# Will this change to a Trainium2 kernel pass its check?

The kernel runs 3 model parts in a row (bertb, ebf, cerebras) on the 8 cores of one Trainium2 chip. It is written with Tile and Bass and kept as a source tree under src/, which a build step joins into one file. The check builds it, runs it in the instruction-level simulator with the race detector on, and compares the outputs with a reference. The source before the change passes.

## The change

~~~diff
--- a/src/bertb/attend.py
+++ b/src/bertb/attend.py
@@ -1,6 +1,7 @@
 from src.bertb import project
-from src.bertb.config import SEG0, T
+from src.bertb.config import LOC, SEG0, T
 from src.bertb.project import windows
+from src.common import exchange
 from src.common.types import ACT, ALU, AX
 CHUNKS = (("a", 0, 256), ("a", 256, 512), ("a", 768, 512), ("b", 256, 480), ("b", 0, 256))
 N_KEY = T // 128
@@ -30,9 +31,9 @@
     nc, att = k.nc, k.s.att
     m, g = units(c)[u][1], unit0(c) + u
     nc.vector.wait_ge(att["mx"], 2 * g + 2)
-    if g >= 4:
-        nc.vector.wait_ge(att["rw"], g - 3)
-    nc.vector.tensor_reduce(k.t["nm"][0:m, g % 4 : g % 4 + 1], k.t["pm"][0:m, 2 * g % 8 : 2 * g % 8 + 2], AX.X, ALU.max, negate=True).then_inc(att["nm"], 1)
+    if g >= 8:
+        nc.vector.wait_ge(att["rw"], g - 7)
+    nc.vector.tensor_reduce(k.t["nm"][0:m, g % 8 : g % 8 + 1], k.t["pm"][0:m, 2 * g % 8 : 2 * g % 8 + 2], AX.X, ALU.max, negate=True).then_inc(att["nm"], 1)
 def turn(k, c, u):
     nc, att = k.nc, k.s.att
     m, g = units(c)[u][1], unit0(c) + u
@@ -40,7 +41,7 @@
     if u == 0 and c >= 2:
         nc.tensor.wait_ge(att["mv"], c - 1)
     row = k.arena.bank(mix_bank(c), 1, m, 128 * u, row0=64)
-    nc.tensor.matmul(row, k.t["nm"][0:m, g % 4 : g % 4 + 1], k.t["ident"][0:m, 0:m], start=True, stop=True).then_inc(att["rw"], 1)
+    nc.tensor.matmul(row, k.t["nm"][0:m, g % 8 : g % 8 + 1], k.t["ident"][0:m, 0:m], start=True, stop=True).then_inc(att["rw"], 1)
 def row_copy(k, c):
     head, q0, nq = CHUNKS[c]
     k.nc.scalar.wait_ge(k.s.att["rw"], unit0(c + 1))
@@ -101,11 +102,16 @@
             by = lambda ap: ap.rearrange("p (g r q) -> p g r q", g=3, r=8)
         op = nc.vector.tensor_tensor(out, by(num), by(t["kept"][:, half, 0:nq]), ALU.mult)
     op.then_inc(att["mv"], 1)
+HALVES = [(c, u, half) for c in range(len(CHUNKS)) for u in range(len(units(c))) for half in range(2)]
+EARLY = 8
+def step(j):
+    return (j - EARLY) * 27 // 20 if j < 28 else 2 * j - 28
 def ahead(c, i):
-    u = len(units(c))
-    if i < 8:
-        return [(score, c, j // 2, j % 2) for j in range(2 * u) if 8 * j // (2 * u) == i]
-    return [(turn, c, j) for j in range(u) if (j == u - 1) == (i == 9)]
+    out = [(score, *HALVES[j]) for j in range(EARLY, len(HALVES)) if step(j) == N_KEY * c + i]
+    if i >= 8 and c + 1 < len(CHUNKS):
+        u = len(units(c + 1))
+        out += [(turn, c + 1, j) for j in range(u) if (j == u - 1) == (i == 9)]
+    return out
 def run(k, item):
     item[0](k, *item[1:])
     if item[0] is score and item[3] == 1:
@@ -119,14 +125,15 @@
     nc.scalar.wait_ge(s.pe, n.pe)
     nc.vector.wait_ge(s.pe, n.pe)
     nc.vector.memset(k.t["mixa"][:, T:], 0.0)
-    for u in range(2):
-        run(k, (score, 0, u, 0))
-        run(k, (score, 0, u, 1))
-        project.values(k, n, u)
+    for c in range(3):
+        for half in HALVES[2 * c : 2 * c + 2]:
+            run(k, (score, *half))
+        project.values(k, n, c)
     turn(k, 0, 0)
     turn(k, 0, 1)
     row_copy(k, 0)
-    project.values(k, n, 2)
+    for half in HALVES[6:EARLY]:
+        run(k, (score, *half))
     nc.tensor.wait_ge(s.act, n.act + 3)
     n = n._replace(pe=n.pe + 3, act=n.act + 3)
     for c in range(len(CHUNKS)):
@@ -137,7 +144,7 @@
             if i == 1 and c:
                 inverse(k, n, c - 1)
                 mix(k, n, c - 1)
-            for item in ahead(c + 1, i) if c + 1 < len(CHUNKS) else ():
+            for item in ahead(c, i):
                 run(k, item)
             product(k, c, i)
             if i + 2 < N_KEY:
@@ -147,7 +154,7 @@
     inverse(k, n, c)
     mix(k, n, c)
     return n._replace(act=n.act + 2 * len(CHUNKS), dve=n.dve + 4)
-def windows_of_a(k, n):
+def send_a(k, n):
     nc, s, t = k.nc, k.s, k.t
     nc.gpsimd.wait_ge(s.att["mv"], 3)
     nc.gpsimd.wait_ge(s.pool, n.pool)
@@ -155,5 +162,13 @@
     nc.gpsimd.tensor_copy(send[:, :, 0:64], t["mixa"][:, 0:SEG0].rearrange("p (r q) -> p r q", r=8)).then_inc(s.pool, 1)
     segs = windows(t["mixa"], SEG0 - 4, 40).rearrange("p (g r) q -> p g r q", g=3)
     nc.gpsimd.tensor_copy(send[:, :, 64:].rearrange("p r (g q) -> p g r q", g=3), segs).then_inc(s.pool, 1)
+    nc.gpsimd.wait_ge(s.pool, n.pool + 2)
+    scatter(k, slice(0, 64), "mix0a")
     return n._replace(pool=n.pool + 2)
+def send_b(k):
+    k.nc.gpsimd.wait_ge(k.s.att["mv"], len(CHUNKS))
+    scatter(k, slice(64, 128), "mix0b")
+def scatter(k, rows, sem):
+    t = k.t
+    exchange.scatter(k, t["recv"][rows, :, 0:LOC], t["send"][rows].rearrange("p r q -> p (r q)"), sem, "R p (S f) -> S p R f")
 
--- a/src/bertb/config.py
+++ b/src/bertb/config.py
@@ -10,6 +10,7 @@
 SEG0 = 512
 LOC = 64 + SEGS * WIN
 TILES = ((0, 64), (64, 120))
+WIDE = 64 + 128
 HALF = LOC // 2
 EPS = 1e-5
 
--- a/src/bertb/ffn.py
+++ b/src/bertb/ffn.py
@@ -1,11 +1,16 @@
-from src.bertb.config import D, EPS, LOC, TILES
+from src.bertb.config import D, EPS, LOC, TILES, WIDE
 from src.bertb.plan import B_DOWN, B_O
 from src.common import norm, stream, transpose
 from src.common.types import ACT, ALU
 from src.common.vec import column
 ORDER = (1, 0)
+COLS = {0: slice(0, 64), 1: slice(64, WIDE)}
 def pair(k, bank, m):
     return k.arena.bank(bank, m, 1024).rearrange("p (b x) -> p b x", b=2)[:, :, 0:384]
+def pads(k, n):
+    for name in ("recv", "x1T", "hidT"):
+        k.nc.gpsimd.memset(k.t[name][:, :, LOC:], 0.0).then_inc(k.s.pool, 1)
+    return n._replace(pool=n.pool + 3)
 def halves(ap):
     return ap.rearrange("p (b x) -> p b x", b=2)
 def project(k, n):
@@ -15,20 +20,22 @@
     nc.tensor.wait_ge(s.first["rows0"], 32)
     nc.tensor.wait_ge(s.att["mx"], 2 * 16)
     for i in ORDER:
-        m = TILES[i][1]
+        m = (64, 128)[i]
         for b in range(2):
             ps = pair(k, 2 * i, m)[:, b]
-            nc.tensor.matmul(ps, t["ident"][0:m, 0:m], t["own"][0:m, i, 384 * b : 384 * b + 384], start=True, stop=False)
+            nc.tensor.matmul(ps, t["ident"][0 : TILES[i][1], 0:m], t["own"][0 : TILES[i][1], i, 384 * b : 384 * b + 384], start=True, stop=False)
             nc.tensor.matmul(ps, t["ones"][0:1, 0:m], t["rows0"][0:1, B_O + 384 * b : B_O + 384 * b + 384], start=False, stop=False)
     for w in wo:
         stream.arrived(nc.tensor, s, w)
-    nc.tensor.wait_ge(s.rx["mix0"], 16)
+    nc.tensor.wait_ge(s.rx["mix0a"], 16)
+    nc.tensor.wait_ge(s.rx["mix0b"], 16)
+    nc.tensor.wait_ge(s.pool, n.pool)
     for i in ORDER:
-        first, m = TILES[i]
+        m = (64, 128)[i]
         for r in range(8):
             for b in range(2):
                 op = nc.tensor.matmul(
-                    pair(k, 2 * i, m)[:, b], t["recv"][:, r, first : first + m], wo[r % 2].tensor[:, r // 2, 384 * b : 384 * b + 384], start=False, stop=r == 7
+                    pair(k, 2 * i, m)[:, b], t["recv"][:, r, COLS[i]], wo[r % 2].tensor[:, r // 2, 384 * b : 384 * b + 384], start=False, stop=r == 7
                 )
         op.then_inc(s.pe, 1)
     return n._replace(pe=n.pe + 2)
@@ -66,21 +73,21 @@
             nc.tensor.wait_ge(s.act, n.act + h - 3)
         ps = k.arena.bank(h % 4, 128, LOC)
         for c in range(6):
-            op = nc.tensor.matmul(ps, w.tensor[:, c, 128 * (h % 6) : 128 * (h % 6) + 128], t["x1T"][:, c, :], start=c == 0, stop=c == 5)
+            op = nc.tensor.matmul(ps, w.tensor[:, c, 128 * (h % 6) : 128 * (h % 6) + 128], t["x1T"][:, c, 0:LOC], start=c == 0, stop=c == 5)
         op.then_inc(s.pe, 1)
         nc.scalar.wait_ge(s.pe, n.pe + h + 1)
         bias = t["vec"][:, column("bertb_b_up") + h : column("bertb_b_up") + h + 1]
-        nc.scalar.activation(out=t["hidT"][:, h, :], in_=ps, func=ACT.Gelu_apprx_tanh, bias=bias).then_inc(s.act, 1)
+        nc.scalar.activation(out=t["hidT"][:, h, 0:LOC], in_=ps, func=ACT.Gelu_apprx_tanh, bias=bias).then_inc(s.act, 1)
     return n._replace(pe=n.pe + 24, act=n.act + 24)
 def down(k, n):
     nc, s, t = k.nc, k.s, k.t
     for i in ORDER:
-        first, m = TILES[i]
+        m = (64, 128)[i]
         for b in range(2):
             ps = pair(k, 4 + 2 * i, m)[:, b]
             nc.tensor.matmul(ps, t["ones"][0:1, 0:m], t["rows0"][0:1, B_DOWN + 384 * b : B_DOWN + 384 * b + 384], start=True, stop=False)
             for c in range(3):
-                x1 = t["x1T"][:, 3 * b + c, first : first + m]
+                x1 = t["x1T"][:, 3 * b + c, COLS[i]]
                 nc.tensor.matmul(ps[:, 128 * c : 128 * c + 128], x1, t["ident"][:], start=False, stop=False)
     for h in range(24):
         w = k.u[f"bertb_down{h // 6}"]
@@ -88,10 +95,10 @@
             stream.arrived(nc.tensor, s, w)
         nc.tensor.wait_ge(s.act, n.act + h + 1)
         for i in ORDER:
-            first, m = TILES[i]
+            m = (64, 128)[i]
             for b in range(2):
                 op = nc.tensor.matmul(
-                    pair(k, 4 + 2 * i, m)[:, b], t["hidT"][:, h, first : first + m], w.tensor[:, h % 6, 384 * b : 384 * b + 384], start=False, stop=h == 23
+                    pair(k, 4 + 2 * i, m)[:, b], t["hidT"][:, h, COLS[i]], w.tensor[:, h % 6, 384 * b : 384 * b + 384], start=False, stop=h == 23
                 )
             if h == 23 or (h % 6 == 5 and i == ORDER[1]):
                 op.then_inc(s.pe, 1)
--- a/src/bertb/plan.py
+++ b/src/bertb/plan.py
@@ -1,5 +1,5 @@
 from concourse import bass
-from src.bertb.config import D, HALF, LOC, T
+from src.bertb.config import D, HALF, LOC, T, WIDE
 from src.common import arena as A
 from src.common.stream import Unit, by_chunks
 from src.common.types import BF16, F32
@@ -15,8 +15,8 @@
         ("qbn", [64, PAD], BF16, 50016),
         ("qb", [128, 8 * HALF], BF16, 52608),
         ("vab", [128, 10, 2, 128], BF16, 54080),
-        ("recv", [128, 8, LOC], BF16, 59200),
-        ("rows0", [1, 2112], BF16, 62144),
+        ("recv", [128, 8, WIDE], BF16, 59200),
+        ("rows0", [1, 2112], BF16, 62272),
         ("own", [120, 2, D], BF16, 67136),
         ("gm_bm", [120, 2, D], BF16, 70208),
         ("pm", [128, 8], F32, 73280),
@@ -32,9 +32,9 @@
     ]
     ffn = [
         ("zhat", [120, 2, D], BF16, 15360),
-        ("x1T", [128, 6, LOC], BF16, 18432),
-        ("hidT", [128, 24, LOC], BF16, 20640),
-        ("tmp", [120, 2, D], F32, 29472),
+        ("x1T", [128, 6, WIDE], BF16, 18432),
+        ("hidT", [128, 24, WIDE], BF16, 20736),
+        ("tmp", [120, 2, D], F32, 29952),
     ]
     return A.table(arena, A.WORK, A.END, first + over_xs + ffn)
 PE_PROJECT, PE_VEC, PE_ATTEND, PE_OUT, PE_NORM, PE_UP, PE_DOWN, PE_END = 0, 16, 19, 22, 24, 28, 52, 57
--- a/src/cerebras/plan.py
+++ b/src/cerebras/plan.py
@@ -24,7 +24,7 @@
             ("qb_raw", [128, T], BF16, 12448),
             ("qb2", [128, 128], BF16, 12960),
             ("vc", [128, 2, T], BF16, 13216),
-            ("mask", [128, 3, T], BF16, 28320),
+            ("mask", [128, 3, T], BF16, 28448),
             ("prob2", [128, 3, T], BF16, 14240),
             ("prob2T", [128, 3, 2, 128], BF16, 15776),
             ("mix_own", [128, 384], BF16, 17312),
--- a/src/common/consts.py
+++ b/src/common/consts.py
@@ -6,7 +6,7 @@
         arena, A.CONST, A.DIAG,
         [
             ("ident", [128, 128], BF16, 0),
-            ("flip", [128, 120], BF16, 256),
+            ("flip", [128, 128], BF16, 256),
             ("ones", [128, 512], BF16, 512),
             ("vec", [128, 384], F32, 1536),
             ("vec_rows", [128, 3, 128], BF16, 3072),
@@ -26,7 +26,7 @@
     nc.gpsimd.memset(t["ident"][:], 0.0).then_inc(s.pool, 1)
     nc.gpsimd.memset(t["flip"][:], 0.0).then_inc(s.pool, 1)
     nc.gpsimd.wait_ge(s.pool, n.pool + 2)
-    for name, base, step, width in (("ident", 0, -1, 128), ("flip", -119, 1, 120)):
+    for name, base, step, width in (("ident", 0, -1, 128), ("flip", -119, 1, 128)):
         nc.gpsimd.affine_select(
             out=t[name][:], in_=t[name][:], compare_op=ALU.not_equal, fill=1.0, base=base, pattern=[[step, width]], channel_multiplier=1
         ).then_inc(s.pool, 1)
--- a/src/common/sems.py
+++ b/src/common/sems.py
@@ -13,7 +13,7 @@
     sent: object
     done: object
 ATT = ("sc", "mx", "nm", "rw", "rc", "st", "ex", "av", "mv")
-RX = ("mix0", "key0", "key1", "val0", "val1", "hand", "seg2", "mix2a", "mix2b", "row2a", "row2b", "sum2a", "sum2b", "out0", "out1", "out2a", "out2b")
+RX = ("mix0a", "mix0b", "key0", "key1", "val0", "val1", "hand", "seg2", "mix2a", "mix2b", "row2a", "row2b", "sum2a", "sum2b", "out0", "out1", "out2a", "out2b")
 FIRST = ("pid", "wk", "wq", "wv", "x0", "x1", "x2", "x3", "x4", "vec", "row", "rows0", "xpad", "own", "bcast", "pbpad", "row1", "row2", "vec2", "xs2", "ebf_bias0", "ebf_bias1")
 def alloc(tc):
     new = tc.alloc_semaphore
--- a/src/ebf/attend.py
+++ b/src/ebf/attend.py
@@ -13,7 +13,7 @@
         stream.arrived(nc.tensor, s, bias)
     if h >= 2:
         nc.tensor.wait_ge(att["ex"], ATT["ex"] + h - 1)
-    ps = k.arena.bank(2 * (h % 2), LOC, 768)
+    ps = k.arena.bank(2 * (h % 2), 128, 768)
     for g in range(3):
         window = bias.tensor[:, h % 6, 256 * g : 256 * g + 256].rearrange("p (r a i) -> p a r i", r=8, a=2)
         op = accumulate(nc, ps[:, 256 * g : 256 * g + 256], [(t["flip"][0:LOC, :], window)], start=g != 1, stop=False)
@@ -26,7 +26,7 @@
         op = accumulate(nc, ps[:, 256 * g : 256 * g + 256], [(rows_of(t["qT"], h)[:, h // 2, :], keys)], start=False, stop=g != 0)
     op.then_inc(att["sc"], 1)
     nc.vector.wait_ge(att["sc"], ATT["sc"] + h + 1)
-    nc.vector.tensor_reduce(t["max_sum"][:, h : h + 1], ps, AX.X, ALU.max, negate=True).then_inc(att["nm"], 1)
+    nc.vector.tensor_reduce(t["max_sum"][:, h : h + 1], ps[0:LOC], AX.X, ALU.max, negate=True).then_inc(att["nm"], 1)
 def exponential(k, n, h):
     nc, att, t = k.nc, k.s.att, k.t
     nc.scalar.wait_ge(att["nm"], ATT["nm"] + h + 1)
--- a/src/ebf/hand.py
+++ b/src/ebf/hand.py
@@ -4,7 +4,7 @@
 def emit(k, n):
     nc, s, t = k.nc, k.s, k.t
     m, x = 32, t["y1"][0:32, :]
-    nc.gpsimd.wait_ge(s.tx, 80)
+    nc.gpsimd.wait_ge(s.tx, 96)
     nc.gpsimd.wait_ge(s.dve, n.dve)
     nc.gpsimd.wait_ge(s.act, n.act)
     exchange.gather(k, k.dram["y1_all"][:, :], x, "seg2", "R p f -> S (R p) f")
--- a/src/ebf/merge.py
+++ b/src/ebf/merge.py
@@ -43,22 +43,23 @@
     nc.tensor.wait_ge(s.dve, n.dve)
     nc.tensor.wait_ge(s.act, n.act)
     for b in range(2):
-        ps = pair(k.arena, 4, OWN)[:, b]
+        ps = pair(k.arena, 4, 128)[:, b]
         part = slice(384 * b, 384 * b + 384)
         accumulate(nc, ps, [(t["sel"][:], t["y0"][0:LOC, 1, part])], stop=False)
-        accumulate(nc, ps, [(t["ones"][0:1, 0:OWN], t["rows1"][0:1, B_MERGE + 384 * b : B_MERGE + 384 * b + 384])], start=False, stop=False)
+        accumulate(nc, ps, [(t["ones"][0:1, 0:128], t["rows1"][0:1, B_MERGE + 384 * b : B_MERGE + 384 * b + 384])], start=False, stop=False)
     for g in range(3):
         for c in range(4 * g, 4 * g + 4):
             x = t["pairT"][:, c, :].rearrange("p (g q) -> p g q", g=3)
             op = accumulate(nc, k.arena.bank(g, 128, OWN, OWN * (c % 4)), [(t["dg3"][:, c, j, :], x[:, :, j : j + 32]) for j in range(3)])
         op.then_inc(s.pe, 1)
-        out = t["mT"][:, 4 * g : 4 * g + 4, :].rearrange("p c q -> p (c q)")
+        out = t["mT"][:, 4 * g : 4 * g + 4, 0:OWN]
         if g % 2:
             nc.scalar.wait_ge(s.pe, n.pe + g + 1)
-            nc.scalar.copy(out, k.arena.bank(g, 128, 4 * OWN)).then_inc(s.act, 1)
+            nc.scalar.copy(out, k.arena.bank(g, 128, 4 * OWN).rearrange("p (c q) -> p c q", c=4)).then_inc(s.act, 1)
         else:
             nc.vector.wait_ge(s.pe, n.pe + g + 1)
-            nc.vector.tensor_copy(out, k.arena.bank(g, 128, 4 * OWN)).then_inc(s.dve, 1)
+            nc.vector.tensor_copy(out, k.arena.bank(g, 128, 4 * OWN).rearrange("p (c q) -> p c q", c=4)).then_inc(s.dve, 1)
+    nc.tensor.wait_ge(s.pool, n.pool)
     for i in range(2):
         stream.arrived(nc.tensor, s, k.u[f"ebf_merge{i}"])
     for c in range(12):
@@ -66,7 +67,7 @@
             nc.tensor.wait_ge(s.act if c == 4 else s.dve, n.act + 1 if c == 4 else n.dve + 1 + c // 8)
         w = k.u[f"ebf_merge{c // 6}"].tensor[:, c % 6]
         for b in range(2):
-            op = accumulate(nc, pair(k.arena, 4, OWN)[:, b], [(t["mT"][:, c, :], w[:, 384 * b : 384 * b + 384])], start=False, stop=c == 11)
+            op = accumulate(nc, pair(k.arena, 4, 128)[:, b], [(t["mT"][:, c, :], w[:, 384 * b : 384 * b + 384])], start=False, stop=c == 11)
     op.then_inc(s.pe, 1)
     return n._replace(pe=n.pe + 4, dve=n.dve + 2, act=n.act + 1)
 
--- a/src/ebf/mlp.py
+++ b/src/ebf/mlp.py
@@ -35,22 +35,22 @@
         ps = k.arena.bank(h % 4, 128, OWN)
         accumulate(nc, ps, [(w.tensor[:, c, 128 * (h % 6) : 128 * (h % 6) + 128], t["h2T"][:, c, :]) for c in range(6)]).then_inc(s.pe, 1)
         nc.scalar.wait_ge(s.pe, n.pe + h + 1)
-        nc.scalar.activation(out=t["hid1T"][:, h, :], in_=ps, func=ACT.Silu, bias=bias[h]).then_inc(s.act, 1)
+        nc.scalar.activation(out=t["hid1T"][:, h, 0:OWN], in_=ps, func=ACT.Silu, bias=bias[h]).then_inc(s.act, 1)
     return n._replace(pe=n.pe + 12, act=n.act + 12)
 def down(k, n):
     nc, s, t = k.nc, k.s, k.t
     for b in range(2):
-        ps = pair(k.arena, 6, OWN)[:, b]
+        ps = pair(k.arena, 6, 128)[:, b]
         part = slice(384 * b, 384 * b + 384)
-        accumulate(nc, ps, [(t["ident"][0:OWN, 0:OWN], t["x2"][:, part])], stop=False)
-        accumulate(nc, ps, [(t["ones"][0:1, 0:OWN], t["rows1"][0:1, B_DOWN + 384 * b : B_DOWN + 384 * b + 384])], start=False, stop=False)
+        accumulate(nc, ps, [(t["ident"][0:OWN, :], t["x2"][:, part])], stop=False)
+        accumulate(nc, ps, [(t["ones"][0:1, 0:128], t["rows1"][0:1, B_DOWN + 384 * b : B_DOWN + 384 * b + 384])], start=False, stop=False)
     for h in range(12):
         w = k.u[f"ebf_down{h // 6}"]
         if h % 6 == 0:
             stream.arrived(nc.tensor, s, w)
         nc.tensor.wait_ge(s.act, n.act + h + 1)
         for b in range(2):
-            op = accumulate(nc, pair(k.arena, 6, OWN)[:, b], [(t["hid1T"][:, h, :], w.tensor[:, h % 6, 384 * b : 384 * b + 384])], start=False, stop=h == 11)
+            op = accumulate(nc, pair(k.arena, 6, 128)[:, b], [(t["hid1T"][:, h, :], w.tensor[:, h % 6, 384 * b : 384 * b + 384])], start=False, stop=h == 11)
     op.then_inc(s.pe, 1)
     n = n._replace(pe=n.pe + 12, act=n.act + 12)
     nc.vector.wait_ge(s.pe, n.pe + 1)
--- a/src/ebf/plan.py
+++ b/src/ebf/plan.py
@@ -36,7 +36,7 @@
             ("diag_g", [LOC, LOC], F32, 27840),
             ("gated", [128, 12, MID], BF16, 22112),
             ("pairT", [128, 12, MID], BF16, 24576),
-            ("mT", [128, 12, OWN], BF16, 15392),
+            ("mT", [128, 12, 128], BF16, 15392),
             ("ones_f", [128, 128], F32, 27328),
             ("prob", [128, 2, D], BF16, 29344),
             ("probT", [128, 2, 6, 128], BF16, 32416),
@@ -47,16 +47,16 @@
             ("hgT", [128, 6, LOC], BF16, 57056),
             ("key_own", [128, 6, OWN], BF16, 58496),
             ("value_own", [OWN, D], BF16, 59648),
-            ("qT", [128, 6, LOC], BF16, 61184),
+            ("qT", [128, 6, 128], BF16, 61184),
             ("x2", [OWN, D], BF16, 65792),
             ("xhat2", [OWN, D], BF16, 67328),
             ("h2T", [128, 6, OWN], BF16, 68864),
-            ("hid1T", [128, 12, OWN], BF16, 70016),
+            ("hid1T", [128, 12, 128], BF16, 18464),
             ("y1", [OWN, D], BF16, 61184),
             ("hand_all", [128, 8, 6, 32], BF16, 62720),
-            ("max_sum", [LOC, 24], F32, 27232),
-            ("sel", [LOC, OWN], BF16, 27040),
-            ("ha_own", [128, 6, OWN], BF16, 68864),
+            ("max_sum", [LOC, 24], F32, 28320),
+            ("sel", [LOC, 128], BF16, 27040),
+            ("ha_own", [128, 6, 128], BF16, 68672),
             ("xhat3", [32, D], BF16, 54080),
             ("hand_own", [128, 6, 32], BF16, 58496),
         ],
--- a/src/ebf/project.py
+++ b/src/ebf/project.py
@@ -29,12 +29,13 @@
     w = k.u["ebf_v"]
     stream.arrived(nc.tensor, s, w)
     nc.tensor.wait_ge(s.first["row1"], 48)
-    nc.vector.tensor_copy(t["ha_own"][:].rearrange("p c (g q) -> p c g q", g=3), t["haT"][:].rearrange("p c (g q) -> p c g q", g=3)[:, :, :, 4:36]).then_inc(s.dve, 1)
+    nc.vector.tensor_copy(t["ha_own"][:, :, 0:OWN].rearrange("p c (g q) -> p c g q", g=3), t["haT"][:].rearrange("p c (g q) -> p c g q", g=3)[:, :, :, 4:36]).then_inc(s.dve, 1)
     nc.tensor.wait_ge(s.dve, n.dve + 1)
+    nc.tensor.wait_ge(s.pool, n.pool)
     for b in range(2):
-        ps = pair(k.arena, 6, OWN)[:, b]
+        ps = pair(k.arena, 6, 128)[:, b]
         part = slice(384 * b, 384 * b + 384)
-        accumulate(nc, ps, [(t["ones"][0:1, 0:OWN], t["rows1"][0:1, B_V + 384 * b : B_V + 384 * b + 384])], stop=False)
+        accumulate(nc, ps, [(t["ones"][0:1, 0:128], t["rows1"][0:1, B_V + 384 * b : B_V + 384 * b + 384])], stop=False)
         accumulate(nc, ps, [(t["ha_own"][:, c, :], w.tensor[:, c, part]) for c in range(6)], start=False).then_inc(s.pe, 1)
     nc.vector.wait_ge(s.pe, n.pe + 1)
     nc.vector.tensor_copy(t["value_own"][:, 0:384], pair(k.arena, 6, OWN)[:, 0]).then_inc(s.dve, 1)
@@ -43,7 +44,7 @@
     return n._replace(pe=n.pe + 2, dve=n.dve + 2, act=n.act + 1)
 def send(k, n):
     nc, s, t = k.nc, k.s, k.t
-    nc.gpsimd.wait_ge(s.tx, 16)
+    nc.gpsimd.wait_ge(s.tx, 32)
     for i in range(2):
         nc.gpsimd.wait_ge(s.dve, n.dve - 3 + i)
         nc.gpsimd.wait_ge(s.act, n.act - 3 + 2 * i)
@@ -66,6 +67,6 @@
         ps = k.arena.bank(6 + m % 2, 128, LOC)
         accumulate(nc, ps, [(w.tensor[:, c, 128 * m : 128 * m + 128], t["haT"][:, c, :]) for c in range(6)]).then_inc(s.pe, 1)
         nc.scalar.wait_ge(s.pe, n.pe + m + 1)
-        nc.scalar.activation(out=t["qT"][:, m, :], in_=ps, func=ACT.Identity, bias=bias[m], scale=0.125).then_inc(s.act, 1)
+        nc.scalar.activation(out=t["qT"][:, m, 0:LOC], in_=ps, func=ACT.Identity, bias=bias[m], scale=0.125).then_inc(s.act, 1)
     return n._replace(pe=n.pe + 6, act=n.act + 6)
 
--- a/src/ebf/taps.py
+++ b/src/ebf/taps.py
@@ -1,6 +1,6 @@
 from src.common.types import ALU
 from src.common.vec import column
-from src.ebf.config import LOC, own
+from src.ebf.config import LOC, OWN, own
 def gate(k, n):
     k.nc.gpsimd.wait_ge(k.s.dve, n.dve)
     k.nc.gpsimd.wait_ge(k.s.pool, n.pool)
@@ -16,7 +16,15 @@
     return n._replace(pool=n.pool + 13)
 def select(k, n):
     k.nc.gpsimd.memset(k.t["ones_f"][:], 1.0).then_inc(k.s.pool, 1)
-    k.nc.gpsimd.tensor_copy(k.t["sel"][:].rearrange("p (g q) -> p g q", g=3), own(k.t["ident"][0:LOC, 0:LOC])).then_inc(k.s.pool, 1)
+    for name, first in (("sel", OWN), ("ha_own", OWN), ("qT", LOC)):
+        k.nc.gpsimd.memset(k.t[name][..., first:], 0.0).then_inc(k.s.pool, 1)
+    k.nc.gpsimd.wait_ge(k.s.pool, n.pool + 4)
+    k.nc.gpsimd.tensor_copy(k.t["sel"][:, 0:OWN].rearrange("p (g q) -> p g q", g=3), own(k.t["ident"][0:LOC, 0:LOC])).then_inc(k.s.pool, 1)
+    return n._replace(pool=n.pool + 5)
+def late_pads(k, n):
+    k.nc.gpsimd.wait_ge(k.s.dve, n.dve)
+    for name in ("mT", "hid1T"):
+        k.nc.gpsimd.memset(k.t[name][:, :, OWN:], 0.0).then_inc(k.s.pool, 1)
     return n._replace(pool=n.pool + 2)
 def diagonals(k, out, first, taps):
     t, shape = k.t, [128, taps, 128]
--- a/src/schedule.py
+++ b/src/schedule.py
@@ -55,10 +55,9 @@
     n = vec.transpose(nc, s, n, k.arena, t["vec_rows"], t["ident"], t["vec"], 0)
     n = taps.gate(k, n)
     n = attend.emit(k, n)
-    n = attend.windows_of_a(k, n)
-    nc.gpsimd.wait_ge(s.att["mv"], len(attend.CHUNKS))
-    nc.gpsimd.wait_ge(s.pool, n.pool)
-    exchange.scatter(k, t["recv"][:], t["send"][:].rearrange("p r q -> p (r q)"), "mix0", "R p (S f) -> S p R f")
+    n = attend.send_a(k, n)
+    attend.send_b(k)
+    n = ffn.pads(k, n)
     n = taps.merge(k, n)
     n = ffn.project(k, n)
     nc.sync.wait_ge(s.pe, n.pe)
@@ -79,6 +78,7 @@
     output.send(k, n)
     n = gate.up(k, n)
     n = gate.scale(k, n)
+    n = taps.late_pads(k, n)
     n = ebf_project.queries(k, n)
     n = ebf_attend.emit(k, n)
     k.nc.sync.wait_ge(k.s.dve, n.dve)
@@ -110,7 +110,7 @@
         cer_output.send(k, n, i)
     for i in range(2):
         exchange.collect(k, "out2" + "ab"[i], 1)
-    exchange.leave(k, 13, output.SENDS + ebf_output.SENDS + 2)
+    exchange.leave(k, 14, output.SENDS + ebf_output.SENDS + 2)
 def store(tc, outs, dram, t):
     nc = tc.nc
     with tc.If(nc.partition_id() == 0):
~~~

## Review

No result stands before this one. The change touches bertb attention order, the exchange in two halves, padded tiles and their offsets, and wait counts in ebf. In src/schedule.py, in which order are the stages emitted, and which counters does each stage carry into the next one?

~~~text
$ cat -n src/schedule.py | sed -n '1,80p'
1	from contextlib import ExitStack
2	from src.bertb import attend, ffn, load, output, project
3	from src.bertb import plan as bertb_plan
4	from src.cerebras import attend as cer_attend
5	from src.cerebras import load as cer_load
6	from src.cerebras import mlp as cer_mlp
7	from src.cerebras import out as cer_out
8	from src.cerebras import output as cer_output
9	from src.cerebras import plan as cer_plan
10	from src.cerebras import project as cer_project
11	from src.common import arena as A
12	from src.common import consts, exchange, sems, stream, vec
13	from src.common.kernel import Kernel
14	from src.common.types import BF16, Counts
15	from src.ebf import attend as ebf_attend
16	from src.ebf import gate, hand, merge, mlp, norm_in, taps
17	from src.ebf import load as ebf_load
18	from src.ebf import output as ebf_output
19	from src.ebf import plan as ebf_plan
20	from src.ebf import project as ebf_project
21	def run(tc, ins, outs):
22	    nc = tc.nc
23	    with ExitStack() as stack:
24	        arena = A.Arena(nc, stack)
25	        t = consts.tensors(arena) | bertb_plan.tensors(arena) | ebf_plan.tensors(arena) | cer_plan.tensors(arena)
26	        shapes = {"y0": [1280, 768], "y1": [768, 768], "y1_all": [256, 768], "xpad": [264, 768], "pbpad": [12, ebf_plan.PB]}
27	        dram = {name: nc.dram_tensor(f"{name}_rows", shape, BF16) for name, shape in shapes.items()}
28	        pid = nc.sync.partition_id()
29	        units = stream.place(arena, bertb_plan.units(ins) + ebf_plan.units(ins, dram["pbpad"], pid) + cer_plan.units(ins, pid))
30	        k = Kernel(nc, sems.alloc(tc), t, units, arena, ins, dram)
31	        done = {(k.s.done, 1): [dram["y0"][:]], (k.s.done, 2): [dram["y1"][:]], (k.s.done, 3): [t["y2_all0"][:]]}
32	        rest = [x[:] for name, x in t.items() if name != "y2_all0"] + [u.tensor[:] for u in units.values()]
33	        done[k.s.done, 4] = rest + [arena.psum[:]] + [dram[x][:] for x in ("y1_all", "xpad", "pbpad")]
34	        with tc.tile_critical(name="stack", done=done):
35	            n = bertb(k, pid)
36	            n = ebf(k, n, pid)
37	            cerebras(k, n, pid)
38	        store(tc, outs, dram, t)
39	def bertb(k, pid):
40	    nc, s, t = k.nc, k.s, k.t
41	    n = Counts()
42	    consts.load_id(nc, s, t)
43	    load.first_act(k)
44	    load.first_sync(k)
45	    n = consts.emit(nc, s, n, t)
46	    load.rows_sync(k)
47	    load.own_sync(k, pid)
48	    vec.load(nc, s, k.ins, t["vec_rows"])
49	    cer_load.columns(k, pid)
50	    ebf_load.position_bias(k)
51	    stream.load(nc, s, [u for u in k.u.values() if u.after <= bertb_plan.PE_OUT])
52	    n = project.frames(k, n)
53	    n = project.emit(k, n)
54	    n = project.half_of_b(k, n)
55	    n = vec.transpose(nc, s, n, k.arena, t["vec_rows"], t["ident"], t["vec"], 0)
56	    n = taps.gate(k, n)
57	    n = attend.emit(k, n)
58	    n = attend.windows_of_a(k, n)
59	    nc.gpsimd.wait_ge(s.att["mv"], len(attend.CHUNKS))
60	    nc.gpsimd.wait_ge(s.pool, n.pool)
61	    exchange.scatter(k, t["recv"][:], t["send"][:].rearrange("p r q -> p (r q)"), "mix0", "R p (S f) -> S p R f")
62	    n = taps.merge(k, n)
63	    n = ffn.project(k, n)
64	    nc.sync.wait_ge(s.pe, n.pe)
65	    ebf_load.rows(k)
66	    stream.load(nc, s, [u for u in k.u.values() if bertb_plan.PE_OUT < u.after <= ebf_plan.PE_ATTEND])
67	    n = ffn.norm_a(k, n)
68	    before_up = n
69	    ffn.up(k, n)
70	    n = ffn.down(k, before_up)
71	    n = ffn.norm_m(k, n, 1, bertb_plan.PE_END - 1)
72	    return taps.select(k, n)
73	def ebf(k, n, pid):
74	    n = norm_in.emit(k, n)
75	    n = ebf_project.keys(k, n)
76	    n = ebf_project.values(k, n)
77	    ebf_project.send(k, n)
78	    n = ffn.norm_m(k, n, 0, bertb_plan.PE_END)
79	    output.send(k, n)
80	    n = gate.up(k, n)
~~~

In src/ebf/plan.py, where does each ebf tile lie, and which tiles stand next to the enlarged mT, qT, sel, ha_own and the moved hid1T and max_sum?

~~~text
$ cat -n src/ebf/plan.py | sed -n '1,80p'
1	from concourse import bass
2	from src.bertb import plan as before
3	from src.common import arena as A
4	from src.common.stream import Unit, by_chunks
5	from src.common.types import BF16, F32
6	from src.ebf.config import D, LOC, MID, OWN
7	PE_NORM = before.PE_END
8	PE_KEYS = PE_NORM + 2
9	PE_VALUES = PE_KEYS + 6
10	PE_GATE = PE_VALUES + 2
11	PE_QUERIES = PE_GATE + 27
12	PE_ATTEND = PE_QUERIES + 6
13	PE_PROJECT = PE_ATTEND + 7
14	PE_MERGE = PE_PROJECT + 8
15	PE_NORM_M = PE_MERGE + 4
16	PE_UP = PE_NORM_M + 2
17	PE_DOWN = PE_UP + 12
18	PE_HAND = PE_DOWN + 1
19	PE_END = PE_HAND + 1
20	B_V, B_MERGE, B_DOWN = 0, 768, 1536
21	PB = 1552
22	def tensors(arena):
23	    diagonals = A.table(arena, A.DIAG, A.WORK, [("dg7", [128, 12, 7, 128], BF16, 0), ("dg3", [128, 12, 3, 128], BF16, 21504)])
24	    return diagonals | A.table(
25	        arena, A.WORK, A.END,
26	        [
27	            ("rows1", [1, 2304], BF16, 0),
28	            ("mixn", [128, D], BF16, 4608),
29	            ("mixT1", [128, 6, LOC], BF16, 6144),
30	            ("aT", [128, 12, LOC], BF16, 9632),
31	            ("uT", [128, 12, LOC], BF16, 12512),
32	            ("cT", [128, 12, LOC], BF16, 15392),
33	            ("sq", [128, 12, LOC], BF16, 18272),
34	            ("mean_g", [128, LOC], F32, 21152),
35	            ("var_g", [LOC, 2], F32, 21632),
36	            ("diag_g", [LOC, LOC], F32, 27840),
37	            ("gated", [128, 12, MID], BF16, 22112),
38	            ("pairT", [128, 12, MID], BF16, 24576),
39	            ("mT", [128, 12, OWN], BF16, 15392),
40	            ("ones_f", [128, 128], F32, 27328),
41	            ("prob", [128, 2, D], BF16, 29344),
42	            ("probT", [128, 2, 6, 128], BF16, 32416),
43	            ("key_all", [128, 8, 6, OWN], BF16, 35648),
44	            ("value_all", [128, 6, D], BF16, 44864),
45	            ("xhat", [LOC, D], BF16, 54080),
46	            ("haT", [128, 6, LOC], BF16, 55616),
47	            ("hgT", [128, 6, LOC], BF16, 57056),
48	            ("key_own", [128, 6, OWN], BF16, 58496),
49	            ("value_own", [OWN, D], BF16, 59648),
50	            ("qT", [128, 6, LOC], BF16, 61184),
51	            ("x2", [OWN, D], BF16, 65792),
52	            ("xhat2", [OWN, D], BF16, 67328),
53	            ("h2T", [128, 6, OWN], BF16, 68864),
54	            ("hid1T", [128, 12, OWN], BF16, 70016),
55	            ("y1", [OWN, D], BF16, 61184),
56	            ("hand_all", [128, 8, 6, 32], BF16, 62720),
57	            ("max_sum", [LOC, 24], F32, 27232),
58	            ("sel", [LOC, OWN], BF16, 27040),
59	            ("ha_own", [128, 6, OWN], BF16, 68864),
60	            ("xhat3", [32, D], BF16, 54080),
61	            ("hand_own", [128, 6, 32], BF16, 58496),
62	        ],
63	    )
64	def units(ins, pbpad, pid):
65	    w = lambda name, c0, c1: ins[f"ebf_w_{name}"][:, c0:c1].rearrange("(k p) n -> p k n", p=128)
66	    rows = lambda name, r0, r1: ins[f"ebf_w_{name}"][r0:r1, :].rearrange("(k p) n -> p k n", p=128)
67	    out = [
68	        Unit("ebf_k", [128, 6, D], by_chunks(w("k", 0, D), 3), PE_VALUES),
69	        Unit("ebf_v", [128, 6, D], by_chunks(w("v", 0, D), 3), PE_GATE),
70	    ]
71	    for b, done in ((2, 6), (3, 12), (0, 19), (1, 26)):
72	        out.append(Unit(f"ebf_in{b}", [128, 6, D], by_chunks(w("in", D * b, D * b + D), 3), PE_GATE + done))
73	    out.append(Unit("ebf_q", [128, 6, D], by_chunks(w("q", 0, D), 3), PE_ATTEND))
74	    for b in range(2):
75	        window = lambda q: bass.AP(pbpad, pid * -32 + (736 - 256 * (2 - q) + 6 * b * PB), [[1, 40], [PB, 6], [1, D]])
76	        parts = [(slice(40 * q, 40 * q + 40), window(q)) for q in range(3)]
77	        out.append(Unit(f"ebf_bias{b}", [LOC, 6, D], parts[0:2], PE_ATTEND + 2 + 4 * b, parts[2]))
78	    for b in range(2):
79	        out.append(Unit(f"ebf_out{b}", [128, 6, D], by_chunks(rows("out", D * b, D * b + D), 3), PE_PROJECT))
80	    out.append(Unit("ebf_o", [128, 6, D], by_chunks(w("o", 0, D), 3), PE_MERGE))
~~~

In src/bertb/plan.py, where do the bertb tiles lie, and do the wider recv, x1T and hidT still end before their neighbours?

~~~text
$ cat -n src/bertb/plan.py | sed -n '1,57p'
1	from concourse import bass
2	from src.bertb.config import D, HALF, LOC, T
3	from src.common import arena as A
4	from src.common.stream import Unit, by_chunks
5	from src.common.types import BF16, F32
6	PAD = T + 8
7	def tensors(arena):
8	    first = [
9	        ("xs", [128, 10, D], BF16, 0),
10	        ("xT", [128, 6, PAD], BF16, 15360),
11	        ("wkqv", [128, 3, 6, 192], BF16, 30816),
12	        ("ka", [128, T], BF16, 42336),
13	        ("kb", [128, T], BF16, 44896),
14	        ("qa", [128, T], BF16, 47456),
15	        ("qbn", [64, PAD], BF16, 50016),
16	        ("qb", [128, 8 * HALF], BF16, 52608),
17	        ("vab", [128, 10, 2, 128], BF16, 54080),
18	        ("recv", [128, 8, LOC], BF16, 59200),
19	        ("rows0", [1, 2112], BF16, 62144),
20	        ("own", [120, 2, D], BF16, 67136),
21	        ("gm_bm", [120, 2, D], BF16, 70208),
22	        ("pm", [128, 8], F32, 73280),
23	        ("nm", [128, 16], BF16, 73312),
24	        ("y0", [120, 2, D], BF16, 73568),
25	    ]
26	    over_xs = [
27	        ("pt", [128, 4, 512], BF16, 0),
28	        ("mixa", [64, PAD], BF16, 4096),
29	        ("send", [128, 8, LOC], BF16, 6688),
30	        ("rinv", [64, 512], F32, 9632),
31	        ("kept", [64, 2, 480], F32, 11680),
32	    ]
33	    ffn = [
34	        ("zhat", [120, 2, D], BF16, 15360),
35	        ("x1T", [128, 6, LOC], BF16, 18432),
36	        ("hidT", [128, 24, LOC], BF16, 20640),
37	        ("tmp", [120, 2, D], F32, 29472),
38	    ]
39	    return A.table(arena, A.WORK, A.END, first + over_xs + ffn)
40	PE_PROJECT, PE_VEC, PE_ATTEND, PE_OUT, PE_NORM, PE_UP, PE_DOWN, PE_END = 0, 16, 19, 22, 24, 28, 52, 57
41	ATT = {"sc": 32, "mx": 32, "nm": 16, "rw": 16, "rc": 5, "st": 50, "ex": 50, "av": 50, "mv": 5}
42	B_KQV, B_O, B_DOWN = 0, 576, 1344
43	def units(ins):
44	    wo, up, down = ins["bertb_w_o"], ins["bertb_w_up"], ins["bertb_w_down"]
45	    lo, hi = slice(0, 64), slice(64, 128)
46	    out = []
47	    for h in range(2):
48	        a = bass.AP(wo, 128 * h * D, [[D, 64], [192 * D, 4], [1, D]])
49	        b = bass.AP(wo, 64 * D, [[D, 64], [192 * D, 4], [1, D]])
50	        out.append(Unit(f"bertb_wo{h}", [128, 4, D], [(lo, a), (hi, b)], PE_NORM))
51	    for b in range(4):
52	        src = up[:, 768 * b : 768 * b + 768].rearrange("(k p) n -> p k n", p=128)
53	        out.append(Unit(f"bertb_up{b}", [128, 6, 768], by_chunks(src, 3), PE_UP + 6 * b + 6))
54	    for b in range(4):
55	        src = down[768 * b : 768 * b + 768, :].rearrange("(k p) n -> p k n", p=128)
56	        out.append(Unit(f"bertb_down{b}", [128, 6, D], by_chunks(src, 3), PE_DOWN + b + 1 + b // 3))
57	    return out
~~~

src/bertb/plan.py showed tmp at 29472, 6144 bytes, so ending 35616; at 29952 it ends at 36096, past key_all at 35648 in src/ebf/plan.py. Hazards named: tmp against key_all, hid1T on sq and mean_g, mT on cT, pad writes on hidT, tx counts. src/schedule.py lines 57 to 72 showed that the scatter was one gpsimd transfer after all five chunks. In src/common/exchange.py, which memory and semaphores do scatter, gather, collect and leave touch, and does a remote core write directly into recv or key_all?

~~~text
$ cat -n src/common/exchange.py | sed -n '1,29p'
1	from concourse import replica_groups as groups
2	N_CORE = 8
3	ARRIVED = 16
4	def scatter(k, out, in_, sem, pattern):
5	    k.nc.gpsimd.remote_dma_broadcast_einops(out, in_, remote_sem=k.s.rx[sem], local_sem=k.s.tx, rearrange=pattern)
6	def gather(k, out, in_, sem, pattern, **sizes):
7	    k.nc.gpsimd.remote_dma_broadcast_einops(out, in_, remote_sem=k.s.rx[sem], local_sem=k.s.tx, repeat=pattern, sizes=sizes or None)
8	def arms(k):
9	    for arm in k.nc.gpsimd.switch_core_id(n=128):
10	        rank = arm.logical % N_CORE
11	        phys = groups.logical_to_physical_core_id(arm.logical - rank)
12	        to = type(arm.pa).from_phys(phys)
13	        mask = groups.get_dma_mask_from_physical(arm.pa.phys, phys)
14	        def send(out, in_, sem):
15	            k.nc.gpsimd.remote_dma(
16	                out_ap=out, in_ap=in_, remote_sem=k.s.rx[sem], local_sem=k.s.sent, pid=to.pnc, routing_id=to.rid, dma_engine_mask=mask
17	            )
18	        yield rank, send
19	def collect(k, sem, count):
20	    for arm in k.nc.gpsimd.switch_core_id(n=128):
21	        if arm.logical % N_CORE == 0:
22	            k.nc.gpsimd.wait_ge(k.s.rx[sem], count * sum(engines(r) for r in range(N_CORE)))
23	    k.nc.gpsimd.nop().then_inc(k.s.done, 1)
24	def leave(k, broadcasts, sends):
25	    for arm in k.nc.gpsimd.switch_core_id(n=128):
26	        k.nc.gpsimd.wait_ge(k.s.sent, engines(arm.logical % N_CORE) * sends)
27	    k.nc.gpsimd.wait_ge(k.s.tx, ARRIVED * broadcasts)
28	def engines(rank):
29	    return 16 if rank < 4 else 8
~~~

src/common/exchange.py lines 4 to 7 showed that scatter and gather are broadcast DMAs that raise the receiver's rx and the sender's tx, with no wait of their own; the scatter is thus remote. src/ebf/plan.py lines 32 to 54 placed cT at 15392, sq at 18272 and mean_g at 21152, where the enlarged mT and the moved hid1T now lie. In src/ebf/gate.py, which engines read and write those three tiles last?

~~~text
$ cat -n src/ebf/gate.py | sed -n '1,73p'
1	from src.common import stream
2	from src.common.mm import accumulate, cols
3	from src.common.types import ACT, ALU
4	from src.common.vec import column
5	from src.ebf.config import CH, EPS, LOC
6	ORDER = tuple(range(12, 24)) + tuple(range(12))
7	SUM_AT, VAR_AT = 13, 20
8	def up(k, n):
9	    nc, s, t = k.nc, k.s, k.t
10	    bias = cols(t["vec"], column("ebf_b_in"), 24)
11	    for i, h in enumerate(ORDER):
12	        if i == SUM_AT:
13	            sum_channels(k, n)
14	            center(k, n)
15	        if i == VAR_AT:
16	            variance(k, n)
17	        w = k.u[f"ebf_in{h // 6}"]
18	        if h % 6 == 0:
19	            stream.arrived(nc.tensor, s, w)
20	        if i >= 4:
21	            nc.tensor.wait_ge(s.act, n.act + i - 3)
22	        else:
23	            nc.tensor.wait_ge(s.dve, n.dve)
24	            nc.tensor.wait_ge(s.act, n.act)
25	        ps = k.arena.bank(i % 4, 128, LOC)
26	        accumulate(nc, ps, [(w.tensor[:, c, 128 * (h % 6) : 128 * (h % 6) + 128], t["hgT"][:, c, :]) for c in range(6)]).then_inc(s.pe, 1)
27	        nc.scalar.wait_ge(s.pe, n.pe + i + 1 + (i >= SUM_AT) + (i >= VAR_AT))
28	        dst = t["uT"][:, h - 12, :] if h >= 12 else t["aT"][:, h, :]
29	        nc.scalar.activation(out=dst, in_=ps, func=ACT.Gelu_apprx_tanh, bias=bias[h]).then_inc(s.act, 1)
30	    nc.tensor.wait_ge(s.dve, n.dve + 5)
31	    accumulate(nc, k.arena.bank(4, 128, LOC), [(t["ones_f"][0:LOC, :], t["diag_g"][:])]).then_inc(s.pe, 1)
32	    return n._replace(pe=n.pe + 27, act=n.act + 24, dve=n.dve + 5, pool=n.pool + 1)
33	def sum_channels(k, n):
34	    k.nc.tensor.wait_ge(k.s.act, n.act + 12)
35	    ones = k.t["ones"][:, 0:128]
36	    accumulate(k.nc, k.arena.bank(4, 128, LOC), [(ones, k.t["uT"][:, c, :]) for c in range(12)]).then_inc(k.s.pe, 1)
37	def everywhere(stat):
38	    return stat.unsqueeze(1).broadcast_to([128, 12, LOC])
39	def center(k, n):
40	    nc, s, t = k.nc, k.s, k.t
41	    nc.vector.wait_ge(s.pe, n.pe + SUM_AT + 1)
42	    nc.vector.tensor_scalar(t["mean_g"][:], k.arena.bank(4, 128, LOC), 1.0 / CH, None, ALU.mult).then_inc(s.dve, 1)
43	    nc.vector.wait_ge(s.dve, n.dve + 1)
44	    nc.vector.tensor_tensor(t["cT"][:], t["uT"][:], everywhere(t["mean_g"][:]), ALU.subtract).then_inc(s.dve, 1)
45	    nc.vector.wait_ge(s.dve, n.dve + 2)
46	    nc.vector.tensor_tensor(t["sq"][:], t["cT"][:], t["cT"][:], ALU.mult).then_inc(s.dve, 1)
47	def variance(k, n):
48	    nc, s, t = k.nc, k.s, k.t
49	    nc.tensor.wait_ge(s.dve, n.dve + 3)
50	    var = k.arena.bank(5, LOC, 1)
51	    accumulate(nc, var, [(t["sq"][:, c, :], t["ones"][:, 0:1]) for c in range(12)]).then_inc(s.pe, 1)
52	    nc.vector.wait_ge(s.pe, n.pe + VAR_AT + 2)
53	    nc.vector.tensor_scalar(t["var_g"][:, 0:1], var, 1.0 / CH, EPS, ALU.mult, ALU.add).then_inc(s.dve, 1)
54	    nc.gpsimd.wait_ge(s.dve, n.dve + 4)
55	    nc.gpsimd.tensor_tensor(t["var_g"][:, 1:2], t["var_g"][:, 0:1], t["par"][0:LOC, 4:5], ALU.pow).then_inc(s.pool, 1)
56	    nc.vector.wait_ge(s.pool, n.pool + 1)
57	    nc.vector.tensor_scalar(t["diag_g"][:], t["ident"][0:LOC, 0:LOC], t["var_g"][:, 1:2], None, ALU.mult).then_inc(s.dve, 1)
58	def scale(k, n):
59	    nc, s, t = k.nc, k.s, k.t
60	    nc.vector.wait_ge(s.pe, n.pe)
61	    nc.vector.tensor_tensor(t["cT"][:], t["cT"][:], everywhere(k.arena.bank(4, 128, LOC)), ALU.mult).then_inc(s.dve, 1)
62	    gain, bias = cols(t["vec"], column("ebf_g_s"), 12), cols(t["vec"], column("ebf_b_s"), 12)
63	    nc.vector.wait_ge(s.dve, n.dve + 1)
64	    nc.scalar.wait_ge(s.dve, n.dve + 1)
65	    for c in range(7):
66	        nc.vector.tensor_scalar(t["uT"][:, c, :], t["cT"][:, c, :], gain[c], bias[c], ALU.mult, ALU.add).then_inc(s.dve, 1)
67	    for c in range(7, 12):
68	        nc.scalar.activation(out=t["uT"][:, c, :], in_=t["cT"][:, c, :], func=ACT.Identity, bias=bias[c], scale=gain[c]).then_inc(s.act, 1)
69	    nc.vector.wait_ge(s.dve, n.dve + 8)
70	    nc.vector.wait_ge(s.act, n.act + 5)
71	    for side, edge in ((2, slice(0, 4)), (3, slice(LOC - 4, LOC))):
72	        nc.vector.tensor_scalar(t["uT"][:, :, edge], t["uT"][:, :, edge], t["par"][:, side : side + 1], None, ALU.mult).then_inc(s.dve, 1)
73	    return n._replace(dve=n.dve + 10, act=n.act + 5)
~~~

src/ebf/gate.py lines 44 to 71 showed cT and sq finished by PE, DVE and ACT before the counts of scale. In src/bertb/ffn.py lines 80 to 112, does norm_m use tmp for tile 1, over which columns and on which engines?

~~~text
$ cat -n src/bertb/ffn.py | sed -n '80,112p'
80	            ps = pair(k, 4 + 2 * i, m)[:, b]
81	            nc.tensor.matmul(ps, t["ones"][0:1, 0:m], t["rows0"][0:1, B_DOWN + 384 * b : B_DOWN + 384 * b + 384], start=True, stop=False)
82	            for c in range(3):
83	                x1 = t["x1T"][:, 3 * b + c, first : first + m]
84	                nc.tensor.matmul(ps[:, 128 * c : 128 * c + 128], x1, t["ident"][:], start=False, stop=False)
85	    for h in range(24):
86	        w = k.u[f"bertb_down{h // 6}"]
87	        if h % 6 == 0:
88	            stream.arrived(nc.tensor, s, w)
89	        nc.tensor.wait_ge(s.act, n.act + h + 1)
90	        for i in ORDER:
91	            first, m = TILES[i]
92	            for b in range(2):
93	                op = nc.tensor.matmul(
94	                    pair(k, 4 + 2 * i, m)[:, b], t["hidT"][:, h, first : first + m], w.tensor[:, h % 6, 384 * b : 384 * b + 384], start=False, stop=h == 23
95	                )
96	            if h == 23 or (h % 6 == 5 and i == ORDER[1]):
97	                op.then_inc(s.pe, 1)
98	    return n._replace(pe=n.pe + 29, act=n.act + 24)
99	def norm_m(k, n, i, pe):
100	    nc, s, t = k.nc, k.s, k.t
101	    m = TILES[i][1]
102	    col = lambda c: t["stat"][0:m, 16 * i + c : 16 * i + c + 1]
103	    ps, tmp = pair(k, 4 + 2 * i, m), t["tmp"][0:m, i, :]
104	    nc.vector.wait_ge(s.first["bcast"], 32)
105	    nc.vector.wait_ge(s.pe, pe)
106	    norm.stats(nc, s, n.dve, n.pool, ps, t["stat"], m, 16 * i, EPS, t["par"], shift=False)
107	    nc.vector.wait_ge(s.dve, n.dve + 3)
108	    nc.vector.scalar_tensor_tensor(halves(tmp), ps, col(norm.MEAN), halves(t["gm_bm"][0:m, 0, :]), ALU.subtract, ALU.mult).then_inc(s.dve, 1)
109	    nc.vector.wait_ge(s.dve, n.dve + 4)
110	    nc.vector.wait_ge(s.pool, n.pool + 2)
111	    nc.vector.scalar_tensor_tensor(t["y0"][0:m, i, :], tmp, col(norm.RSTD), t["gm_bm"][0:m, 1, :], ALU.mult, ALU.add).then_inc(s.dve, 1)
112	    return n._replace(dve=n.dve + 5, pool=n.pool + 2)
~~~

src/bertb/ffn.py lines 103 to 111 showed DVE writing and reading tmp of tile 1 in full. src/schedule.py lines 74 to 78 put keys, values and send before ffn.norm_m of tile 0. In src/ebf/project.py, when does send gather the keys into key_all, and does any wait there cover the receiving core's use of tmp?

~~~text
$ cat -n src/ebf/project.py | sed -n '1,70p'
1	from src.common import exchange, stream
2	from src.common.mm import accumulate, cols, pair
3	from src.common.types import ACT, ALU
4	from src.common.vec import column
5	from src.ebf.config import D, LOC, OWN, own
6	from src.ebf.plan import B_V
7	def keys(k, n):
8	    nc, s, t = k.nc, k.s, k.t
9	    w = k.u["ebf_k"]
10	    stream.arrived(nc.tensor, s, w)
11	    nc.tensor.wait_ge(s.dve, n.dve - 3)
12	    nc.tensor.wait_ge(s.act, n.act - 3)
13	    bias = cols(t["vec"], column("ebf_b_k"), 6)
14	    for m in range(6):
15	        if m >= 2:
16	            nc.tensor.wait_ge(s.act if m % 2 else s.dve, (n.act if m % 2 else n.dve) + m // 2)
17	        ps = k.arena.bank(2 + m % 2, 128, LOC)
18	        accumulate(nc, ps, [(w.tensor[:, c, 128 * m : 128 * m + 128], t["haT"][:, c, :]) for c in range(6)]).then_inc(s.pe, 1)
19	        dst = t["key_own"][:, m, :].rearrange("p (g q) -> p g q", g=3)
20	        if m % 2:
21	            nc.scalar.wait_ge(s.pe, n.pe + m + 1)
22	            nc.scalar.activation(out=dst, in_=own(ps), func=ACT.Identity, bias=bias[m]).then_inc(s.act, 1)
23	        else:
24	            nc.vector.wait_ge(s.pe, n.pe + m + 1)
25	            nc.vector.tensor_scalar(dst, own(ps), bias[m], None, ALU.add).then_inc(s.dve, 1)
26	    return n._replace(pe=n.pe + 6, dve=n.dve + 3, act=n.act + 3)
27	def values(k, n):
28	    nc, s, t = k.nc, k.s, k.t
29	    w = k.u["ebf_v"]
30	    stream.arrived(nc.tensor, s, w)
31	    nc.tensor.wait_ge(s.first["row1"], 48)
32	    nc.vector.tensor_copy(t["ha_own"][:].rearrange("p c (g q) -> p c g q", g=3), t["haT"][:].rearrange("p c (g q) -> p c g q", g=3)[:, :, :, 4:36]).then_inc(s.dve, 1)
33	    nc.tensor.wait_ge(s.dve, n.dve + 1)
34	    for b in range(2):
35	        ps = pair(k.arena, 6, OWN)[:, b]
36	        part = slice(384 * b, 384 * b + 384)
37	        accumulate(nc, ps, [(t["ones"][0:1, 0:OWN], t["rows1"][0:1, B_V + 384 * b : B_V + 384 * b + 384])], stop=False)
38	        accumulate(nc, ps, [(t["ha_own"][:, c, :], w.tensor[:, c, part]) for c in range(6)], start=False).then_inc(s.pe, 1)
39	    nc.vector.wait_ge(s.pe, n.pe + 1)
40	    nc.vector.tensor_copy(t["value_own"][:, 0:384], pair(k.arena, 6, OWN)[:, 0]).then_inc(s.dve, 1)
41	    nc.scalar.wait_ge(s.pe, n.pe + 2)
42	    nc.scalar.copy(t["value_own"][:, 384:], pair(k.arena, 6, OWN)[:, 1]).then_inc(s.act, 1)
43	    return n._replace(pe=n.pe + 2, dve=n.dve + 2, act=n.act + 1)
44	def send(k, n):
45	    nc, s, t = k.nc, k.s, k.t
46	    nc.gpsimd.wait_ge(s.tx, 16)
47	    for i in range(2):
48	        nc.gpsimd.wait_ge(s.dve, n.dve - 3 + i)
49	        nc.gpsimd.wait_ge(s.act, n.act - 3 + 2 * i)
50	        part = slice(3 * i, 3 * i + 3)
51	        to, mine = t["key_all"][:, :, part].rearrange("p r m q -> p r (m q)"), t["key_own"][:, part].rearrange("p m q -> p (m q)")
52	        exchange.gather(k, to, mine, f"key{i}", "R p f -> S p R f")
53	    nc.gpsimd.wait_ge(s.dve, n.dve)
54	    nc.gpsimd.wait_ge(s.act, n.act)
55	    for i in range(2):
56	        part = slice(384 * i, 384 * i + 384)
57	        exchange.gather(k, t["value_all"][:, :, part], t["value_own"][:, part], f"val{i}", "R (g i) f -> S (R i) g f", g=6)
58	def queries(k, n):
59	    nc, s, t = k.nc, k.s, k.t
60	    w = k.u["ebf_q"]
61	    stream.arrived(nc.tensor, s, w)
62	    bias = cols(t["vec"], column("ebf_b_q"), 6)
63	    for m in range(6):
64	        if m >= 2:
65	            nc.tensor.wait_ge(s.act, n.act + m - 1)
66	        ps = k.arena.bank(6 + m % 2, 128, LOC)
67	        accumulate(nc, ps, [(w.tensor[:, c, 128 * m : 128 * m + 128], t["haT"][:, c, :]) for c in range(6)]).then_inc(s.pe, 1)
68	        nc.scalar.wait_ge(s.pe, n.pe + m + 1)
69	        nc.scalar.activation(out=t["qT"][:, m, :], in_=ps, func=ACT.Identity, bias=bias[m], scale=0.125).then_inc(s.act, 1)
70	    return n._replace(pe=n.pe + 6, act=n.act + 6)
~~~

src/ebf/project.py lines 46 to 52 showed key sends waiting on the sender's tx, dve and act. src/schedule.py line 24 builds one Arena and line 25 joins the tables. In src/common/arena.py, what are the bounds, and does table check overlaps?

~~~text
$ cat -n src/common/arena.py | sed -n '1,33p'
1	from src.common.types import BF16, F32, U8
2	BASE = 16512
3	SLOT = 9216
4	N_SLOT = 11
5	CONST = BASE + N_SLOT * SLOT
6	CONST_BYTES = 4096
7	DIAG = CONST + CONST_BYTES
8	DIAG_BYTES = 30720
9	WORK = DIAG + DIAG_BYTES
10	END = 229344
11	BANK = 512
12	class Arena:
13	    def __init__(self, nc, stack):
14	        self.nc = nc
15	        stack.enter_context(nc.sbuf_tensor("slab", [128, END - BASE], U8))
16	        self.psum = nc.alloc_psum_tensor("psum", [128, 8 * BANK], F32)
17	        self.psum16 = self.psum[:].bitcast(BF16)
18	    def place(self, name, shape, dtype, offset):
19	        assert BASE <= offset and offset % 32 == 0, (name, offset)
20	        return self.nc.alloc_sbuf_tensor_at(name, shape, dtype, offset=offset)
21	    def bank(self, b, rows, cols, lo=0, row0=0):
22	        return self.psum[row0 : row0 + rows, b * BANK + lo : b * BANK + lo + cols]
23	    def bank16(self, b, rows, cols, lo=0):
24	        return self.psum16[0:rows, 2 * b * BANK + lo : 2 * b * BANK + lo + cols]
25	def table(arena, base, limit, rows):
26	    out = {}
27	    for name, shape, dtype, offset in rows:
28	        size = 4 if dtype == F32 else 2
29	        for n in shape[1:]:
30	            size *= n
31	        assert base + offset + size <= limit, (name, base + offset + size, limit)
32	        out[name] = arena.place(name, shape, dtype, base + offset)
33	    return out
~~~

In src/common/norm.py, does stats make DVE or gpsimd wait on anything from another core before tmp is used?

~~~text
$ cat -n src/common/norm.py | sed -n '1,23p'
1	from src.common.types import ACT, ALU
2	MEAN, VAR, RSTD, SHIFT = 12, 13, 14, 15
3	REGION = 16
4	def stats(nc, s, dve, pool, x, stat, m, base, eps, par, shift=True):
5	    st = stat[0:m, base : base + 12].rearrange("p (a b) -> p a b", a=2)
6	    for i in range(2):
7	        nc.vector.bn_stats(out=st[:, i, :], in_=x[:, i, :]).then_inc(s.dve, 1)
8	    nc.vector.wait_ge(s.dve, dve + 2)
9	    nc.vector.bn_aggr(out=stat[0:m, base + MEAN : base + VAR + 1], in_=st).then_inc(s.dve, 1)
10	    rstd(nc, s, dve + 3, pool, stat, m, base, eps, par)
11	    if shift:
12	        col = lambda c: stat[0:m, base + c : base + c + 1]
13	        nc.gpsimd.wait_ge(s.pool, pool + 2)
14	        nc.gpsimd.tensor_scalar(col(SHIFT), col(MEAN), col(RSTD), -1.0, ALU.mult, ALU.mult).then_inc(s.pool, 1)
15	def rstd(nc, s, dve, pool, stat, m, base, eps, par):
16	    col = lambda c: stat[0:m, base + c : base + c + 1]
17	    nc.gpsimd.wait_ge(s.dve, dve)
18	    nc.gpsimd.tensor_scalar(col(VAR), col(VAR), eps, None, ALU.add).then_inc(s.pool, 1)
19	    nc.gpsimd.wait_ge(s.pool, pool + 1)
20	    nc.gpsimd.tensor_tensor(col(RSTD), col(VAR), par[0:m, 4:5], ALU.pow).then_inc(s.pool, 1)
21	def normalize(nc, s, out, x, stat, m, base):
22	    col = lambda c: stat[0:m, base + c : base + c + 1]
23	    nc.scalar.activation(out=out, in_=x, func=ACT.Identity, bias=col(SHIFT), scale=col(RSTD)).then_inc(s.act, 1)
~~~

src/schedule.py line 74 puts norm_in between norm_m of tile 1 and the keys. In src/ebf/norm_in.py, is there any wait on another core that would hold the key send of rank 0 until every receiver has left tmp?

~~~text
$ cat -n src/ebf/norm_in.py | sed -n '1,21p'
1	from src.common import norm, transpose
2	from src.common.mm import cols, halves
3	from src.common.vec import column
4	from src.ebf.config import EPS, LOC
5	def emit(k, n):
6	    nc, s, t = k.nc, k.s, k.t
7	    x = t["y0"][0:LOC, 1, :]
8	    nc.vector.wait_ge(s.dve, n.dve)
9	    norm.stats(nc, s, n.dve, n.pool, halves(x), t["stat"], LOC, 16, EPS, t["par"])
10	    nc.scalar.wait_ge(s.pool, n.pool + 3)
11	    norm.normalize(nc, s, t["xhat"][:], x, t["stat"], LOC, 16)
12	    nc.tensor.wait_ge(s.act, n.act + 1)
13	    transpose.to_psum(nc, s, k.arena, t["xhat"], t["ident"], LOC, (0, 1))
14	    nc.vector.wait_ge(s.pe, n.pe + 1)
15	    nc.scalar.wait_ge(s.pe, n.pe + 2)
16	    for out, g, b in (("haT", "ebf_g_a", "ebf_b_a"), ("hgT", "ebf_g_g", "ebf_b_g")):
17	        outs = [t[out][:, c, :] for c in range(6)]
18	        gain, bias = cols(t["vec"], column(g), 6), cols(t["vec"], column(b), 6)
19	        transpose.out_dve(nc, s, k.arena, outs, gain, bias, LOC, 0)
20	        transpose.out_act(nc, s, k.arena, outs, gain, bias, LOC, 1)
21	    return n._replace(dve=n.dve + 9, pool=n.pool + 3, act=n.act + 7, pe=n.pe + 2)
~~~

The norm and norm_in lines showed waits on local counters alone. Does the check report unordered accesses to the bytes shared by tmp and key_all?

## Verdict

1. The change pads tiles, moves tmp, hid1T, max_sum and mask, runs scores earlier and splits the mix scatter.
2. Heaviest risk: tmp was 29472 + 6144 = 35616, below key_all at 35648 (src/ebf/plan.py 43). It is now 29952 + 6144 = 36096. Tile 1 covers 33024 to 36096; the key0 block of rank 0 covers 35648 to 36224 (3 x 96 x 2 = 576, with OWN likely 96). They share 448 bytes.
3. norm_m of tile 1 writes and reads tmp on DVE (src/bertb/ffn.py 108, 111). The key send waits on the sender's tx, dve and act (src/ebf/project.py 46 to 49); norm.py and norm_in.py wait on local counters. No line read holds rank 0 until a receiver leaves tmp. Separate bytes guarded this before. The detector likely reports it.
4. Closed: tx 32, 96 and 14 broadcasts; mT and hid1T over cT and sq (src/ebf/gate.py 52, 70, then late_pads on dve); flip columns 120 to 127 stay zero; pad writes follow att mv 5.

Forecast: data race.

## The check

~~~text
tile_stack_bertb_ebf_cerebras.py: 41 modules, 1903 lines
E   concourse.bass_interp.WorkerRaceCondition: Worker process crashed during simulation: 2 (exit code 1), 3 (exit code 1), 4 (exit code 1), 5 (exit code 1), 6 (exit code 1), 7 (exit code 1), 8 (exit code 1)
E   Worker 2 raised bass_rust.RaceCondition: Multi-core race on timed_kernel/key_all_147: prior op issued by core 1, current op issued by core 0 (detected on core 1)
E   WRITE(timed_kernel/key_all_147) without proper synchronization with prior op READ(timed_kernel/tmp_128) which is core 1 DVE instruction #111, but this WRITE is only synchronized with core 1 DVE instructions through #94.
E   Prior Instruction I-1858 : DVE TensorScalarPtr wait:S[pool]>=51 out=[dt.bfloat16@timed_kernel/y0_119_set+768:[[1536, 120], [1, 768]]] in=[dt.float32@timed_kernel/tmp_128_set+768:[[1536, 120], [1, 768]], dt.float32@timed_kernel/stat_103_set+30:[[32, 120], [1, 1]], dt.bfloat16@timed_kernel/gm_bm_116_set+768:[[1536, 120], [1, 768]]] op0=AluOpType.mult reverse0=False op1=AluOpType.add reverse1=False apply_transpose=False is_tensor_scalar_addr=False is_scalar_tensor_tensor=True is_tensor_tensor_scan=False negate_second_output=False  update:S[dve]++1 layer=timed_kernel
E   Current Instruction I-1980 :  PL RemoteDMABroadcastHostgenTriggerAnt wait:S[act]>=64 out=[dt.bfloat16@timed_kernel/key_all_147_set:[[4608, 128], [576, 8], [1, 288]]] in=[dt.bfloat16@timed_kernel/key_own_152_set:[[576, 128], [1, 288]]] contiguous_bytes=576 remote_sem=146 remote_sem_name=rx_key0 local_sem_update=SyncUpdate(sync_type='semaphore', id=162, ant_name='tx', update_mode='sem-add-imm', update_value=16, update_reg=None) src_stride_d=0 src_stride_i=262144 src_stride_j=0 dst_stride_s=1152 dst_stride_i=262144 dst_stride_j=0 dim_i=128 dim_j=1 dst_shared=False cce=0 cce_dtype=0 replica_group_size=8 port_peer_only=False  layer=timed_kernel
E   Prior READ AP: PhysicalAccessPattern(ap=[[1536, 120], [1, 768]], offset=768, dtype=dt.float32, dynamic_ap_info=None, memref='timed_kernel/tmp_128', memsetref='timed_kernel/tmp_128_set', shape_register=None, bass_ap=None)
E   Current WRITE AP: PhysicalAccessPattern(ap=[[4608, 128], [1, 288]], offset=0, dtype=dt.bfloat16, dynamic_ap_info=None, memref='timed_kernel/key_all_147', memsetref='timed_kernel/key_all_147_set', shape_register=None, bass_ap=None)
E   Shadow view of prior READ:1079
E   Shadow view of current WRITE:1395
E   Prior Instruction Traceback:
E     File "test_sim_stack_bertb_ebf_cerebras.py", line 1161, in test_tile_stack_bertb_ebf_cerebras
E       _rtest()
E     File "test_sim_stack_bertb_ebf_cerebras.py", line 867, in test_tile_stack_bertb_ebf_cerebras
E       _ret = tile_stack_bertb_ebf_cerebras_kernel(tc, ins, outs)
E     File "src/main.py:15, in tile_stack_bertb_ebf_cerebras_kernel
E       schedule__run(tc, ins, outs)
E     File "src/schedule.py:35, in schedule__run
E       n = schedule__bertb(k, pid)
E     File "src/schedule.py:70, in schedule__bertb
E       n = bertb_ffn__norm_m(k, n, 1, bertb_plan__PE_END - 1)
E     File "src/bertb/ffn.py:118, in bertb_ffn__norm_m
E       nc.vector.scalar_tensor_tensor(t["y0"][0:m, i, :], tmp, col(common_norm__RSTD), t["gm_bm"][0:m, 1, :], common_types__ALU.mult, common_types__ALU.add).then_inc(s.dve, 1)
E   Current Instruction Traceback:
E     File "test_sim_stack_bertb_ebf_cerebras.py", line 1161, in test_tile_stack_bertb_ebf_cerebras
E       _rtest()
E     File "test_sim_stack_bertb_ebf_cerebras.py", line 867, in test_tile_stack_bertb_ebf_cerebras
E       _ret = tile_stack_bertb_ebf_cerebras_kernel(tc, ins, outs)
E     File "src/main.py:15, in tile_stack_bertb_ebf_cerebras_kernel
E       schedule__run(tc, ins, outs)
E     File "src/schedule.py:36, in schedule__run
E       n = schedule__ebf(k, n, pid)
E     File "src/schedule.py:76, in schedule__ebf
E       ebf_project__send(k, n)
E     File "src/ebf/project.py:53, in ebf_project__send
E       common_exchange__gather(k, to, mine, f"key{i}", "R p f -> S p R f")
E     File "src/common/exchange.py:7, in common_exchange__gather
E       k.nc.gpsimd.remote_dma_broadcast_einops(out, in_, remote_sem=k.s.rx[sem], local_sem=k.s.tx, repeat=pattern, sizes=sizes or None)
E     File "concourse/bass.py", line 830, in remote_dma_broadcast_einops
E   (The other workers' errors are in this exception's `raised`, and on stderr.)
1 failed
~~~

## Finding the cause

The output answered the question: the detector reports a multi-core race of the key_all write from core 0 against core 1's read of tmp. Does the kernel pass once tmp goes back to 29472, where it shares bytes with the tail of hidT that PE has finished reading by count PE_END?

The message names the remote write of key_all issued by core 0 (src/ebf/project.py line 53) against core 1's DVE read of tmp, element offset 768, in norm_m of tile 1 (src/bertb/ffn.py line 118). The change moved tmp in src/bertb/plan.py from 29472 to 29952, so its 6144 bytes end at 36096, past key_all at 35648. Rank 0 sends its keys on local counters alone, so another core may still use tmp of tile 1. At 29472, tmp ends at 35616. Tile 1 then covers 32544 to 35616, clear of hidT, which ends at 29952. Tile 0 covers 29472 to 32544 and shares 480 bytes with hidT, but norm_m of tile 0 waits for PE_END, after the last matmul of down that reads hidT.

~~~diff
--- a/src/bertb/plan.py
+++ b/src/bertb/plan.py
@@ -34,7 +34,7 @@
         ("zhat", [120, 2, D], BF16, 15360),
         ("x1T", [128, 6, WIDE], BF16, 18432),
         ("hidT", [128, 24, WIDE], BF16, 20736),
-        ("tmp", [120, 2, D], F32, 29952),
+        ("tmp", [120, 2, D], F32, 29472),
     ]
     return A.table(arena, A.WORK, A.END, first + over_xs + ffn)
 PE_PROJECT, PE_VEC, PE_ATTEND, PE_OUT, PE_NORM, PE_UP, PE_DOWN, PE_END = 0, 16, 19, 22, 24, 28, 52, 57
~~~

The race between tmp and key_all goes away, and the check likely passes. The 480 bytes shared by hidT and tmp of tile 0 are written after PE count PE_END, so no new race should appear there. A second fault behind the first one, hidden by the early stop, remains possible.

~~~text
tile_stack_bertb_ebf_cerebras.py: 41 modules, 1903 lines
Relative error of output 0 in the simulator: 3.541e-03
Relative error of output 1 in the simulator: 5.658e-03
Relative error of output 2 in the simulator: 6.308e-03
1 passed
~~~

## Why

In src/bertb/plan.py the change moved tmp from offset 29472 to 29952, so its 6144 bytes ended at 36096, past key_all, which starts at 35648 in src/ebf/plan.py. The first run reported a RaceCondition detected on core 1: core 0's key0 broadcast wrote key_all, unordered with core 1's DVE read of tmp for tile 1 in norm_m. In send of src/ebf/project.py, the waits before that broadcast are on tx, dve and act. Setting the offset back to 29472, with no other edit, made the changed kernel pass, which isolates the placement of tmp. In these runs, tmp ending at 35616, below key_all, held with no wait in send on the receiving core's norm_m of tile 1, while tmp reaching into key_all failed.

Read before the verdict: src/schedule.py:1-80, src/ebf/plan.py:1-80, src/bertb/plan.py:1-57, src/common/exchange.py:1-29, src/ebf/gate.py:1-73, src/bertb/ffn.py:80-112, src/ebf/project.py:1-70, src/common/arena.py:1-33, src/common/norm.py:1-23, src/ebf/norm_in.py:1-21.
